# Will this change to a Trainium2 kernel pass its check?

The kernel runs 4 model parts in a row (aimv2, gmlpb, mamba370, rnnt) on the 8 cores of one Trainium2 chip. It is written with Tile and Bass and kept as a source tree under src/, which a build step joins into one file. The check builds it, runs it in the instruction-level simulator with the race detector on, and compares the outputs with a reference. The source before the change passes.

## The change

~~~diff
--- a/src/common/pe.py
+++ b/src/common/pe.py
@@ -13,8 +13,8 @@
         return k.dve(k.nc.vector.tensor_copy(out, view))
     tiles = view.shape[1]
     for t in range(tiles):
-        last = k.nc.vector.tensor_scalar(out[:, t, :], view[:, t, :], cols[:, t:t + 1], cols[:, tiles + t:tiles + t + 1], ALU.mult, ALU.add)
-    return k.dve(last)
+        c = k.dve(k.nc.vector.tensor_scalar(out[:, t, :], view[:, t, :], cols[:, t:t + 1], cols[:, tiles + t:tiles + t + 1], ALU.mult, ALU.add))
+    return c
 class Feed:
     def __init__(self, *pieces):
         self.queue = list(pieces)
--- a/src/gmlpb/dense_in.py
+++ b/src/gmlpb/dense_in.py
@@ -20,13 +20,13 @@
     return flip_out(k, k["ghT"][:], view, c, column(k, "gmlpb_g_a0", 8))
 def second_half(k, ready, banks):
     nc, pe, act = k.nc, k.pe, k.act
-    k.dve.hold(nc.tensor, ready)
     done = []
     for j in range(3):
         ps = banks[j]
         (name, c0, n), = _weight(k, HALF + 512 * j, 512)
         k.stream.ready(nc.tensor, name)
         for kt in range(4):
+            k.dve.hold(nc.tensor, ready - 3 + kt)
             nc.tensor.matmul(ps[0:ABC, :], k["ghT"][:, kt, :], k[name][:, kt, c0:c0 + n], start=kt == 0, stop=False)
         c = pe(nc.tensor.matmul(ps[0:ABC, :], k["ones"][32:33, 0:ABC], k["brow"][32:33, 512 * j:512 * j + 512], start=False, stop=True))
         pe.hold(nc.scalar, c)
--- a/src/gmlpb/plan.py
+++ b/src/gmlpb/plan.py
@@ -13,7 +13,7 @@
     "gxn": (W + 50976, [ABC, DIM], BF16),
     "ghT": (W + 52000, [128, 4, ABC], BF16),
     "gstats": (W + 52768, [ABC, 32], F32),
-    "gv": (W + 52896, [ABC, HALF], F32),
+    "gv": (W + 52896, [ABC, HALF], BF16),
     "send3_0": (W + 52896, [ABC, CORES, ABC], BF16),
     "send3_1": (W + 54432, [ABC, CORES, ABC], BF16),
     "prod": (W + 55968, [ABC, 16, ABC], BF16),
--- a/src/rnnt/mlp.py
+++ b/src/rnnt/mlp.py
@@ -53,11 +53,10 @@
     view = ps[:, 0:256].rearrange("p (h j t) -> p j h t", h=2, j=4)
     pe.hold(nc.vector, c)
     for j in range(4):
-        last = nc.vector.tensor_scalar(k["rhT"][:, j], view[:, j], g[:, j:j + 1], b[:, j:j + 1], ALU.mult, ALU.add)
-    return dve(last)
+        c = dve(nc.vector.tensor_scalar(k["rhT"][:, j], view[:, j], g[:, j:j + 1], b[:, j:j + 1], ALU.mult, ALU.add))
+    return c
 def up(k, ready):
     nc, pe, act, dve, bias = k.nc, k.pe, k.act, k.dve, column(k, "rnnt_b_mup", 16)
-    dve.hold(nc.tensor, ready)
     k.stream.ready(nc.tensor, "rup0", "rup1", "rdn0", "rdn1")
     done = []
     for g in range(4):
@@ -65,6 +64,7 @@
         for i in range(4):
             f = 4 * g + i
             for kt in range(4):
+                dve.hold(nc.tensor, ready - 3 + kt)
                 last = nc.tensor.matmul(bank[:, 64 * i:64 * i + 64], k[f"rup{f // 8}"][:, kt, 128 * (f % 8):128 * (f % 8) + 128], k["rhT"][:, kt], start=kt == 0, stop=kt == 3)
         c = pe(last)
         out = k["rhid"][:, 4 * g:4 * g + 4, :]
~~~

## Review

The change has flip_out with cols and the rnnt norm increment dve after each of four slices, splits waits, and makes gv BF16. Which lines surround flip_out in src/common/pe.py, and who calls dve there?

~~~text
$ cat -n src/common/pe.py | sed -n '1,60p'
1	from src.common.dims import ALU, BF16
2	def mm(k, out, lhsT, rhs, start, stop=False):
3	    return k.nc.tensor.matmul(out, lhsT, rhs, start=start, stop=stop, skip_group_check=True)
4	def flip(k, bank, src, n, tiles, width=128):
5	    step = 1024 // tiles
6	    ps = bank[:].bitcast(BF16).rearrange("p (t n) -> p t n", n=step)
7	    for t in range(tiles):
8	        last = k.nc.tensor.transpose(ps[0:width, t, 0:n], src[:, width * t:width * t + width], k["ident"][0:n, 0:n])
9	    return ps[0:width, :, 0:n], k.pe(last)
10	def flip_out(k, out, view, count, cols=None):
11	    k.pe.hold(k.nc.vector, count)
12	    if cols is None:
13	        return k.dve(k.nc.vector.tensor_copy(out, view))
14	    tiles = view.shape[1]
15	    for t in range(tiles):
16	        last = k.nc.vector.tensor_scalar(out[:, t, :], view[:, t, :], cols[:, t:t + 1], cols[:, tiles + t:tiles + t + 1], ALU.mult, ALU.add)
17	    return k.dve(last)
18	class Feed:
19	    def __init__(self, *pieces):
20	        self.queue = list(pieces)
21	    def add(self, *pieces):
22	        self.queue += pieces
23	    def take(self, n=1):
24	        for i in range(n):
25	            while self.queue:
26	                try:
27	                    next(self.queue[0])
28	                    break
29	                except StopIteration:
30	                    self.queue.pop(0)
31	            else:
32	                return i
33	        return n
34	    def drain(self):
35	        while self.take():
36	            pass
37	def warm(k, bank, n, columns=512):
38	    for _ in range(n):
39	        last = k.nc.tensor.matmul(bank[:, 0:columns], k["ones"][:], k["ones"][:, 0:1].to_broadcast([128, columns]), start=True, stop=True)
40	    return k.pe(last)
~~~

What does src/gmlpb/dense_in.py do with gv, ghT and the count called ready?

~~~text
$ cat -n src/gmlpb/dense_in.py | sed -n '1,60p'
1	from src.common.dims import ABC, ACT, ALU
2	from src.common.pe import flip, flip_out
3	from src.common.norms import row_stats, rstd
4	from src.common.vectors import column
5	from src.gmlpb.config import DIM, HALF, TILE, U_GROUPS
6	def _weight(k, f, n):
7	    out = []
8	    while n:
9	        step = min(n, 1024 - f % 1024)
10	        out.append((f"win{f // 1024}", f % 1024, step))
11	        f, n = f + step, n - step
12	    return out
13	def norm_in(k, ready, banks):
14	    nc, dve, act = k.nc, k.dve, k.act
15	    x, st, xn = k["y0_0"], k["gstats"], k["gxn"]
16	    act.hold(nc.vector, row_stats(k, st, x, ABC, 1, [(dve, ready)]))
17	    c = dve(nc.vector.tensor_scalar(xn[:], x[:, 0:DIM], st[:, 0:1], st[:, 2:3], ALU.subtract, ALU.mult))
18	    dve.hold(nc.tensor, c)
19	    view, c = flip(k, banks[0], xn[:], ABC, 4)
20	    return flip_out(k, k["ghT"][:], view, c, column(k, "gmlpb_g_a0", 8))
21	def second_half(k, ready, banks):
22	    nc, pe, act = k.nc, k.pe, k.act
23	    k.dve.hold(nc.tensor, ready)
24	    done = []
25	    for j in range(3):
26	        ps = banks[j]
27	        (name, c0, n), = _weight(k, HALF + 512 * j, 512)
28	        k.stream.ready(nc.tensor, name)
29	        for kt in range(4):
30	            nc.tensor.matmul(ps[0:ABC, :], k["ghT"][:, kt, :], k[name][:, kt, c0:c0 + n], start=kt == 0, stop=False)
31	        c = pe(nc.tensor.matmul(ps[0:ABC, :], k["ones"][32:33, 0:ABC], k["brow"][32:33, 512 * j:512 * j + 512], start=False, stop=True))
32	        pe.hold(nc.scalar, c)
33	        done.append(act(nc.scalar.activation(k["gv"][:, 512 * j:512 * j + 512], ps[0:ABC, :], ACT.Gelu_apprx_tanh)))
34	    return done
35	def norm_second(k, done):
36	    nc, act, dve = k.nc, k.act, k.dve
37	    v, st = k["gv"], k["gstats"]
38	    for j in range(3):
39	        act.hold(nc.vector, done[j])
40	        dve(nc.vector.bn_stats(st[:, 8 + 6 * j:14 + 6 * j], v[:, 512 * j:512 * j + 512]))
41	    dve.hold(nc.vector)
42	    return dve(nc.vector.bn_aggr(st[:, 0:2], st[:, 8:26]))
43	def rstd_second(k, ready):
44	    st = k["gstats"]
45	    return rstd(k, st[:, 2:3], st[:, 1:2], [(k.dve, ready)])
46	def scale_second(k, ready):
47	    nc, dve = k.nc, k.dve
48	    v, vn, st = k["gv"], k["gvn"], k["gstats"]
49	    k.act.hold(nc.vector, ready)
50	    dve(nc.vector.tensor_scalar(vn[:], v[:], st[:, 0:1], st[:, 2:3], ALU.subtract, ALU.mult))
51	    dve.hold(nc.vector)
52	    dve(nc.vector.tensor_tensor(vn[:], vn[:], k["gs"][:], ALU.mult))
53	    dve.hold(nc.vector)
54	    return dve(nc.vector.tensor_tensor(vn[:], vn[:], k["bs"][:], ALU.add))
55	def first_half(k, banks):
56	    nc, pe, out = k.nc, k.pe, []
57	    for g, (u0, cnt) in enumerate(U_GROUPS):
58	        ps = banks[g]
59	        for i in range(cnt):
60	            f = TILE * (u0 + i)
~~~

Which tensors in src/gmlpb/plan.py lie at the bytes of gv, and what offsets and types do they carry?

~~~text
$ cat -n src/gmlpb/plan.py | sed -n '1,60p'
1	from src.common.arena import EXTRA, RECV
2	from src.common.arena import WORK as W
3	from src.common.dims import ABC, BF16, CORES, F32
4	from src.gmlpb.config import DIM, HALF, T
5	WPP = [W + 12352, W + 13888, W + 16640, W + 18176, *(EXTRA + 1536 * i for i in range(4))]
6	PLAN = {
7	    **{f"wpp{i}": (WPP[i], [ABC, CORES, ABC], BF16) for i in range(8)},
8	    "y1": (W + 15552, [ABC, DIM], BF16),
9	    "wposT": (W + 20480, [ABC, CORES, T], BF16),
10	    "gs": (W + 41728, [ABC, HALF], BF16),
11	    "bs": (W + 44800, [ABC, HALF], BF16),
12	    "brow": (W + 47872, [128, HALF], BF16),
13	    "gxn": (W + 50976, [ABC, DIM], BF16),
14	    "ghT": (W + 52000, [128, 4, ABC], BF16),
15	    "gstats": (W + 52768, [ABC, 32], F32),
16	    "gv": (W + 52896, [ABC, HALF], F32),
17	    "send3_0": (W + 52896, [ABC, CORES, ABC], BF16),
18	    "send3_1": (W + 54432, [ABC, CORES, ABC], BF16),
19	    "prod": (W + 55968, [ABC, 16, ABC], BF16),
20	    "gvn": (W + 59040, [ABC, HALF], BF16),
21	    "uT": (W + 62112, [ABC, 16, ABC], BF16),
22	    "recv2": (RECV + 2560, [ABC, CORES, 192], BF16),
23	    "recv3_0": (RECV + 5632, [ABC, CORES, ABC], BF16),
24	    "recv3_1": (RECV + 7168, [ABC, CORES, ABC], BF16),
25	}
~~~

How does src/rnnt/mlp.py order the rhT writes, the up matmuls and the readers of their counts?

~~~text
$ cat -n src/rnnt/mlp.py | sed -n '1,80p'
1	from src.common.dims import ACT, ALU, BF16
2	from src.common.pe import mm, warm
3	from src.common.norms import rstd
4	from src.common.vectors import column
5	HALF = 30
6	BANK = (7, 0)
7	def residual(k, h, ready):
8	    k.dve.hold(k.nc.tensor, ready)
9	    k.stream.ready(k.nc.tensor, "rwo")
10	    for kt in range(-1, 4):
11	        for j in range(4):
12	            out, cols = k.bank[BANK[h]][32 * j:32 * j + 32, 0:128], slice(128 * j, 128 * j + 128)
13	            if kt < 0:
14	                last = mm(k, out, k["ident"][0:64, HALF * h:HALF * h + 32], k["y2"][:, cols], True)
15	            else:
16	                last = mm(k, out, k["trC"][:, kt, HALF * h:HALF * h + 32], k["rwo"][:, kt, cols], False, kt == 3)
17	    return k.pe(last)
18	def statistics(k, h, count):
19	    nc, dve, x3, st = k.nc, k.dve, k["x3"], k["rstats"]
20	    k.pe.hold(nc.vector, count)
21	    dve(nc.vector.tensor_tensor(x3[:, h, :], k.bank[BANK[h]][:, 0:128], k["bo"][:], ALU.add))
22	    dve.hold(nc.vector)
23	    dve(nc.vector.bn_stats(st[:, 8 + 6 * h:14 + 6 * h], x3[:, h, :]))
24	    dve.hold(nc.vector)
25	    return dve(nc.vector.bn_aggr(st[:, 2 * h:2 * h + 2], st[:, 8 + 6 * h:14 + 6 * h]))
26	def norm(k):
27	    nc, pe, act, dve, st = k.nc, k.pe, k.act, k.dve, k["rstats"]
28	    rows = st[:, 0:4].rearrange("p (h s) -> p s h", s=2)
29	    mean, spread = st[:, 4:6], st[:, 6:8]
30	    warm(k, k.bank[3], 2)
31	    dve.hold(nc.tensor)
32	    c = pe(nc.tensor.matmul(k.bank[1][:, 0:2], k["fold4"][:], rows[:, 0], start=True, stop=True))
33	    warm(k, k.bank[3], 2)
34	    pe.hold(nc.vector, c)
35	    dve(nc.vector.tensor_copy(mean, k.bank[1][:, 0:2]))
36	    dve.hold(nc.vector)
37	    dve(nc.vector.tensor_tensor(spread, rows[:, 0], mean, ALU.subtract))
38	    dve.hold(nc.vector)
39	    dve(nc.vector.tensor_tensor(spread, spread, spread, ALU.mult))
40	    dve.hold(nc.vector)
41	    dve.hold(nc.tensor, dve(nc.vector.tensor_tensor(spread, spread, rows[:, 1], ALU.add)))
42	    c = pe(nc.tensor.matmul(k.bank[1][:, 0:2], k["fold4"][:], spread, start=True, stop=True))
43	    warm(k, k.bank[3], 3)
44	    act.hold(nc.vector, rstd(k, st[:, 20:22], k.bank[1][:, 0:2], [(pe, c)]))
45	    ps = k.bank[7][:].bitcast(BF16)
46	    for h in range(2):
47	        c = dve(nc.vector.tensor_scalar(k["rhn"][:, h, :], k["x3"][:, h, :], st[:, 4 + h:5 + h], st[:, 20 + h:21 + h], ALU.subtract, ALU.mult))
48	        dve.hold(nc.tensor, c)
49	        last = nc.tensor.transpose(ps[:, 128 * h:128 * h + 128], k["rhn"][:, h, :], k["ident"][:])
50	    c = pe(last)
51	    warm(k, k.bank[3], 3)
52	    g, b = column(k, "rnnt_g_m", 4), column(k, "rnnt_b_m", 4)
53	    view = ps[:, 0:256].rearrange("p (h j t) -> p j h t", h=2, j=4)
54	    pe.hold(nc.vector, c)
55	    for j in range(4):
56	        last = nc.vector.tensor_scalar(k["rhT"][:, j], view[:, j], g[:, j:j + 1], b[:, j:j + 1], ALU.mult, ALU.add)
57	    return dve(last)
58	def up(k, ready):
59	    nc, pe, act, dve, bias = k.nc, k.pe, k.act, k.dve, column(k, "rnnt_b_mup", 16)
60	    dve.hold(nc.tensor, ready)
61	    k.stream.ready(nc.tensor, "rup0", "rup1", "rdn0", "rdn1")
62	    done = []
63	    for g in range(4):
64	        bank = k.bank[2 + g]
65	        for i in range(4):
66	            f = 4 * g + i
67	            for kt in range(4):
68	                last = nc.tensor.matmul(bank[:, 64 * i:64 * i + 64], k[f"rup{f // 8}"][:, kt, 128 * (f % 8):128 * (f % 8) + 128], k["rhT"][:, kt], start=kt == 0, stop=kt == 3)
69	        c = pe(last)
70	        out = k["rhid"][:, 4 * g:4 * g + 4, :]
71	        if g % 2:
72	            pe.hold(nc.vector, c)
73	            dve.hold(nc.vector)
74	            dve(nc.vector.tensor_tensor(k["rtmp"][:], bank[:, 0:256].rearrange("p (i t) -> p i t", i=4), bias[:, 4 * g:4 * g + 4].unsqueeze(2).to_broadcast([128, 4, 64]), ALU.add))
75	            dve.hold(nc.vector)
76	            done.append((dve, dve(nc.vector.tensor_scalar(out, k["rtmp"][:], 0.0, None, ALU.max))))
77	        else:
78	            pe.hold(nc.scalar, c)
79	            for i in range(4):
80	                last = nc.scalar.activation(out[:, i], bank[:, 64 * i:64 * i + 64], ACT.Relu, bias=bias[:, 4 * g + i:4 * g + i + 1])
~~~

Which lines of src/ name gv, flip_out, second_half or the class that holds the semaphore counts?

~~~text
$ grep -rnE '"gv"|flip_out|second_half|def hold|class ' src
src/aimv2/norm.py:4:from src.common.pe import flip, flip_out
src/aimv2/norm.py:8:class Norm:
src/aimv2/norm.py:39:            self.drained[i] = (k.dve, flip_out(k, out, self.view, self.turned[i]))
src/aimv2/project.py:2:from src.common.pe import flip, flip_out
src/aimv2/project.py:47:        last = flip_out(k, h2T[:, 4 * n:4 * n + 4, 0:ABC], view, c)
src/aimv2/dense.py:51:        done = dense_in.second_half(k, ready, k.bank[0:3])
src/aimv2/attention.py:9:from src.common.pe import Feed, flip_out, warm
src/aimv2/attention.py:37:                flip_out(k, k["ga"][:].unsqueeze(1), *view)
src/aimv2/scores.py:4:class Scores:
src/aimv2/attend.py:4:class Attend:
src/common/kit.py:4:class Banks:
src/common/kit.py:13:class Kit:
src/common/arena.py:12:class Arena:
src/common/stream.py:4:class Stream:
src/common/lanes.py:1:class Lane:
src/common/lanes.py:12:    def hold(self, engine, count=None):
src/common/lanes.py:17:class Ring:
src/common/vectors.py:4:from src.common.pe import flip, flip_out
src/common/vectors.py:42:    flip_out(k, k["cols"][:].unsqueeze(1), view, c)
src/common/vectors.py:44:    flip_out(k, k["ucols"][:].unsqueeze(1), view, c)
src/common/pe.py:10:def flip_out(k, out, view, count, cols=None):
src/common/pe.py:18:class Feed:
src/gmlpb/dense_in.py:2:from src.common.pe import flip, flip_out
src/gmlpb/dense_in.py:20:    return flip_out(k, k["ghT"][:], view, c, column(k, "gmlpb_g_a0", 8))
src/gmlpb/dense_in.py:21:def second_half(k, ready, banks):
src/gmlpb/dense_in.py:33:        done.append(act(nc.scalar.activation(k["gv"][:, 512 * j:512 * j + 512], ps[0:ABC, :], ACT.Gelu_apprx_tanh)))
src/gmlpb/dense_in.py:37:    v, st = k["gv"], k["gstats"]
src/gmlpb/dense_in.py:48:    v, vn, st = k["gv"], k["gvn"], k["gstats"]
src/gmlpb/plan.py:16:    "gv": (W + 52896, [ABC, HALF], F32),
src/gmlpb/position.py:13:class Turn:
src/mamba370/mix.py:3:class Mix:
src/mamba370/project.py:13:class Project:
src/mamba370/own.py:2:from src.common.pe import flip, flip_out
src/mamba370/own.py:15:    return flip_out(k, k["send4"][:], view, c)
src/rnnt/drive.py:2:from src.common.pe import flip, flip_out, mm
src/rnnt/drive.py:8:    dve.hold(nc.tensor, flip_out(k, xT[:], view, c))
src/build.py:43:class Module:
src/build.py:112:            self.edit(n.lineno, line.index(n.name.encode(), line.index(b"class " if isinstance(n, ast.ClassDef) else b"def ", n.col_offset) + 4), n.name, self.prefix + n.name)
~~~

Hazards: a shared DVE count passed by unrelated increments; ready not being the last of four; the ordering of kt slices; gv as BF16 in bn_stats; bytes of gv, send3 and prod. How does Lane count and hold?

~~~text
$ cat -n src/common/lanes.py | sed -n '1,60p'
1	class Lane:
2	    def __init__(self, tc, name):
3	        self.sem, self.n, self.seen = tc.alloc_semaphore(name), 0, {}
4	    def restart(self):
5	        self.n, self.seen = 0, {}
6	    def __call__(self, inst, by=1):
7	        inst.then_inc(self.sem, by)
8	        self.n += by
9	        return self.n
10	    def dma(self, inst):
11	        return self(inst, 16)
12	    def hold(self, engine, count=None):
13	        count = self.n if count is None else count
14	        if count > self.seen.get(engine.engine, 0):
15	            engine.wait_ge(self.sem, count)
16	            self.seen[engine.engine] = count
17	class Ring:
18	    def __init__(self, items):
19	        self.items, self.turn = list(items), -1
20	        self.credit = [None] * len(self.items)
21	    def take(self, *engines):
22	        self.turn += 1
23	        credit = self.credit[self.turn % len(self.items)]
24	        for lane, count in credit or ():
25	            for engine in engines:
26	                lane.hold(engine, count)
27	        return self.items[self.turn % len(self.items)]
28	    def give(self, *credit):
29	        self.credit[self.turn % len(self.items)] = credit
~~~

The grep showed second_half called in src/aimv2/dense.py at line 51 with ready and banks 0 to 2. Where does ready come from there, and what DVE work stands between?

~~~text
$ cat -n src/aimv2/dense.py | sed -n '1,80p'
1	from src.aimv2.down import first_out, first_sums
2	from src.aimv2.gate_up import gate_up
3	from src.aimv2.project import norm, project
4	from src.common import vectors
5	from src.common.dims import ACT, GELU, LN_EXP, SILU
6	from src.common.pe import warm
7	from src.common.section import finished, section
8	from src.gmlpb import dense_in
9	from src.gmlpb.loads import constants
10	from src.gmlpb.position import Turn
11	from src.mamba370 import weights
12	ISSUE = {1: "down01", 2: "win1", 3: "win0", 5: "wout1"}
13	def dense(k):
14	    nc = k.nc
15	    with section(k, "aimv2_dense"):
16	        added, c = project(k)
17	        k.pe.hold(nc.sync, c)
18	        rows = constants(k, k.io[0])
19	        k.stream.issue("wpg")
20	        turn = Turn(k)
21	        turn.tiles(k.bank[4:6])
22	        ready = norm(k, added, c)
23	        k.stream.take(nc.vector)
24	        nc.scalar.preload_act_table_set(SILU)
25	        for _ in range(2):
26	            copied = turn.copy(nc.scalar, k.act)
27	        def behind(g):
28	            if g == 0:
29	                vectors.turn(k, k.bank[6:8])
30	            if g in ISSUE:
31	                k.stream.issue(ISSUE[g])
32	            if g == 1:
33	                weights.halves(k)
34	            if 2 <= g <= 4:
35	                weights.fold(k, g - 2)
36	        ready = gate_up(k, ready, behind)
37	        nc.scalar.preload_act_table_set(LN_EXP)
38	        k.act(nc.scalar.activation(k["hf"][:], k["hdt"][:, 1, :], ACT.Exp))
39	        copied[0].hold(nc.tensor, copied[1])
40	        k.dve.hold(nc.tensor, ready)
41	        first_sums(k, 0, k.bank[4])
42	        ready = first_out(k, 0, k.bank[4])
43	        turn.tiles([k.bank[b] for b in (5, 7, 3, 6)])
44	        warm(k, k.bank[0], 4)
45	        ready = dense_in.norm_in(k, ready, [k.bank[4]])
46	        nc.scalar.preload_act_table_set(GELU)
47	        for engine, lane in ((nc.scalar, k.act), (nc.scalar, k.act), (nc.vector, k.dve), (nc.vector, k.dve)):
48	            copied = turn.copy(engine, lane)
49	        k.io[0].hold(nc.tensor, rows)
50	        k.io[0].hold(nc.vector, rows)
51	        done = dense_in.second_half(k, ready, k.bank[0:3])
52	        nc.scalar.preload_act_table_set(LN_EXP)
53	        c = dense_in.norm_second(k, done)
54	        ready = dense_in.rstd_second(k, c)
55	        send = dense_in.scale_second(k, ready)
56	        finished(k, "gvn", (k.dve, send))
57	        nc.scalar.preload_act_table_set(GELU)
58	        banks = [k.bank[b] for b in (3, 6, 7, 5)]
59	        copied[0].hold(nc.tensor, copied[1])
60	        k.act.hold(nc.tensor, done[0])
61	        counts = dense_in.first_half(k, banks)
62	        k.act.hold(nc.tensor, done[2])
63	        turn.tiles(k.bank[0:2])
64	        dense_in.gelu_first(k, counts, banks)
65	        for _ in range(2):
66	            turned = turn.copy(nc.vector, k.dve)
67	        last = warm(k, k.bank[4], 14)
68	        finished(k, ["wposT", "bank0", "bank1"], turned, (k.pe, last))
69	        finished(k, "bank2", (k.act, done[2]), (k.pe, last))
~~~

Lane lines 6 to 16 count on one semaphore and skip an already seen count. New hazard: prod no longer shares bytes with gv. dense.py line 15 opens a section and lines 56, 68 and 69 call finished, both imported from src/common/section.py. How does a section order its tensors against neighbours?

~~~text
$ cat -n src/common/section.py | sed -n '1,80p'
1	from contextlib import contextmanager
2	@contextmanager
3	def section(k, name):
4	    for lane in k.lanes:
5	        lane.restart()
6	    k.stream.restart()
7	    k.used, k.early, done = {}, {}, {}
8	    with k.tc.tile_critical(name=name, done=done):
9	        yield
10	        ends = [(lane, lane.n) for lane in k.lanes if lane.n and lane not in k.loose]
11	        for tensor_name, tensor in k.used.items():
12	            for lane, count in k.early.get(tensor_name, ends):
13	                done.setdefault((lane.sem, count), []).append(tensor[:])
14	        for lane in k.lanes:
15	            if lane.n:
16	                done.setdefault((lane.sem, lane.n), [])
17	    k.used = None
18	def finished(k, names, *at):
19	    for n in [names] if isinstance(names, str) else names:
20	        k.early[n] = at
21	def behind(k):
22	    t = k["scrap"]
23	    k.dve(k.nc.vector.memset(t[0:1, 0:1], 0.0))
24	    k.act(k.nc.scalar.copy(t[32:33, 0:1], k["eps"][32:33, :]))
25	    if k.pool.n:
26	        k.pool.hold(k.nc.gpsimd)
27	        k.pool(k.nc.gpsimd.memset(t[64:65, 0:1], 0.0))
~~~

section.py lines 8 to 16 hand used tensors with lane counts to tile_critical. Bytes W + 55968 to W + 59040 leave gv with the change. Which plan lines of src/ place tensors at offsets from WORK?

~~~text
$ grep -rnE '\(W|W \+|W, ' src
src/aimv2/plan.py:7:    "hT": (W, [128, 8, T], BF16),
src/aimv2/plan.py:8:    "wqkv": (W + 20480, [128, 8, 3, 128], BF16),
src/aimv2/plan.py:9:    "qT": (W + 26624, [128, T], BF16),
src/aimv2/plan.py:10:    "kT": (W + 29184, [128, T], BF16),
src/aimv2/plan.py:11:    "v": (W + 31744, [128, 10, 132], BF16),
src/aimv2/plan.py:12:    "garows": (W + 34400, [8, 128], BF16),
src/aimv2/plan.py:13:    "ga": (W + 34400 + 256, [128, 8], F32),
src/aimv2/plan.py:14:    "stats1": (W + 34688, [128, 2, 16], F32),
src/aimv2/plan.py:15:    "junk": (W + 34816, [128, DIM], BF16),
src/aimv2/plan.py:16:    **{f"xn{i}": (W + 36864 + 2048 * i, [128, DIM], BF16) for i in range(XN)},
src/aimv2/plan.py:17:    **{f"xt{i}": (W + 45056 + 2048 * i, [128, DIM], BF16) for i in range(TILES)},
src/aimv2/plan.py:18:    **{f"pT{i}": (W + 38912 + 1024 * i, [128, 512], BF16) for i in range(PT)},
src/aimv2/plan.py:19:    "diag": (W + 47104, [128, 4, 128], BF16),
src/aimv2/plan.py:20:    "nmb0": (W + 48128, [128, 512], BF16),
src/aimv2/plan.py:21:    "nmb1": (W + 49152, [128, 512], BF16),
src/aimv2/plan.py:22:    "mixn": (W + 50176, [128, 4, 128], BF16),
src/aimv2/plan.py:30:    "x1_0": (W, [ABC, DIM], F32),
src/aimv2/plan.py:31:    "x1_1": (W + 4096, [128, 512], F32),
src/aimv2/plan.py:32:    "h2_0": (W + 6144, [ABC, DIM], BF16),
src/aimv2/plan.py:33:    "h2_1": (W + 8192, [128, 512], BF16),
src/aimv2/plan.py:34:    "h2T": (W + 9216, [128, 8, OWN], BF16),
src/aimv2/plan.py:35:    "y0_0": (W + 12352, [ABC, DIM], BF16),
src/aimv2/plan.py:36:    "y0_1": (W + 14400, [128, 512], BF16),
src/aimv2/plan.py:37:    "stats2": (W + 15424, [128, 16], F32),
src/aimv2/plan.py:38:    "hid": (W + 32768, [128, 22, OWN], BF16),
src/aimv2/plan.py:39:    "sg0": (W + 39808, [128, 3, OWN], BF16),
src/aimv2/plan.py:40:    "sg1": (W + 40768, [128, 3, OWN], BF16),
src/aimv2/plan.py:41:    "xo_0": (W + 59136, [ABC, DIM], BF16),
src/aimv2/plan.py:42:    "xo_1": (W + 61184, [128, 512], BF16),
src/aimv2/plan.py:43:    "gm_0": (W + 62208, [ABC, DIM], BF16),
src/aimv2/plan.py:44:    "gm_1": (W + 64256, [128, 512], BF16),
src/gmlpb/plan.py:5:WPP = [W + 12352, W + 13888, W + 16640, W + 18176, *(EXTRA + 1536 * i for i in range(4))]
src/gmlpb/plan.py:7:    **{f"wpp{i}": (WPP[i], [ABC, CORES, ABC], BF16) for i in range(8)},
src/gmlpb/plan.py:8:    "y1": (W + 15552, [ABC, DIM], BF16),
src/gmlpb/plan.py:9:    "wposT": (W + 20480, [ABC, CORES, T], BF16),
src/gmlpb/plan.py:10:    "gs": (W + 41728, [ABC, HALF], BF16),
src/gmlpb/plan.py:11:    "bs": (W + 44800, [ABC, HALF], BF16),
src/gmlpb/plan.py:12:    "brow": (W + 47872, [128, HALF], BF16),
src/gmlpb/plan.py:13:    "gxn": (W + 50976, [ABC, DIM], BF16),
src/gmlpb/plan.py:14:    "ghT": (W + 52000, [128, 4, ABC], BF16),
(93 lines in all)
~~~

The read of src/rnnt/mlp.py left open where ready of up comes from. What does down do with banks?

~~~text
$ cat -n src/rnnt/mlp.py | sed -n '78,101p'
78	            pe.hold(nc.scalar, c)
79	            for i in range(4):
80	                last = nc.scalar.activation(out[:, i], bank[:, 64 * i:64 * i + 64], ACT.Relu, bias=bias[:, 4 * g + i:4 * g + i + 1])
81	            done.append((act, act(last)))
82	    return done
83	def down(k, done):
84	    nc, pe, dve, bank = k.nc, k.pe, k.dve, k.bank[6]
85	    dve(nc.vector.tensor_tensor(k["x3"][:], k["x3"][:], k["bmd"][:].unsqueeze(1).to_broadcast([128, 2, 128]), ALU.add))
86	    for f in range(16):
87	        lane, c = done[f // 4]
88	        lane.hold(nc.tensor, c)
89	        for h in range(2):
90	            for j in range(4):
91	                last = mm(k, bank[32 * j:32 * j + 32, 128 * h:128 * h + 128], k["rhid"][:, f, 32 * h:32 * h + 32], k[f"rdn{f // 8}"][:, f % 8, 128 * j:128 * j + 128],
92	                          f == 0 and h == 0, f == 15 and h == 1)
93	    c = pe(last)
94	    for name in ("rwo", "rup0", "rup1", "rdn0", "rdn1"):
95	        k.stream.release(name, pe, c)
96	    pe.hold(nc.vector, c)
97	    dve.hold(nc.vector)
98	    return dve(nc.vector.tensor_tensor(k["y3"][:], bank[:, 0:256].rearrange("p (h f) -> p h f", h=2), k["x3"][:], ALU.add))
99	def mlp(k, ready):
100	    statistics(k, 1, residual(k, 1, ready))
101	    return down(k, up(k, norm(k)))
~~~

The gv change rests on bn_stats accepting a BF16 input. dense_in.py line 16 calls row_stats from src/common/norms.py, which norm_in feeds with y0_0, placed as BF16 in aimv2/plan.py line 35. Is that input passed unconverted, and who increments dve there?

~~~text
$ cat -n src/common/norms.py | sed -n '1,40p'
1	from src.common.dims import ACT
2	def rstd(k, out, var, ready=()):
3	    nc, act = k.nc, k.act
4	    for lane, count in ready:
5	        lane.hold(nc.scalar, count)
6	    act(nc.scalar.activation(out, var, ACT.Ln, bias=k["eps"][0:out.shape[0], :]))
7	    act.hold(nc.scalar)
8	    return act(nc.scalar.activation(out, out, ACT.Exp, scale=-0.5))
9	def row_stats(k, st, x, n, parts, ready=()):
10	    nc, dve = k.nc, k.dve
11	    for lane, count in ready:
12	        lane.hold(nc.vector, count)
13	    for i in range(parts):
14	        dve(nc.vector.bn_stats(st[0:n, 8 + 6 * i:14 + 6 * i], x[0:n, 512 * i:512 * i + 512]))
15	    dve.hold(nc.vector)
16	    c = dve(nc.vector.bn_aggr(st[0:n, 0:2], st[0:n, 8:8 + 6 * parts]))
17	    return rstd(k, st[0:n, 2:3], st[0:n, 1:2], [(dve, c)])
~~~

mlp.py line 101 passes norm's count straight to up. norms.py line 14 calls bn_stats through row_stats, which norm_in feeds with y0_0. Tolerance stays open. Does the changed kernel pass?

## Verdict

1. Change: flip_out with cols and rnnt norm increment dve after each of four slices; tensor waits become ready - 3 + kt; gv becomes BF16.
2. Slices: before, one wait each covered ghT and rhT. Now the counts are ready - 3 to ready; slice kt is written under ready - 3 + kt and read behind it. Lane (lanes.py 6 to 16) skips only reached counts. In norm the tensor engine's earlier wait ends at ready - 4, so the first new wait is real.
3. Banks: second_half writes 0 to 2, up writes 2 to 5; the three late slices read bank 4 (dense.py 45) or bank 7 (mlp.py 45). Earlier vector work stays covered by ready - 3.
4. Deadlock: stream.ready now precedes the dve wait, but no tensor instruction stood between them.
5. Bytes: gv spans 52896 + 2 x 1536 = 55968, where prod starts. It still shares bytes with send3_0 and send3_1. Used tensors go with lane counts to tile_critical (section.py 8 to 16).
6. Types: bn_stats already reads BF16 y0_0 (dense_in.py 15 to 16, norms.py 14). gvn was BF16 already.
7. Weightiest risk: extra rounding of gv. The tolerance was not read, so this is open; one more BF16 rounding before a BF16 result likely stays within it.

Forecast: passes.

## The check

~~~text
tile_stack_aimv2_gmlpb_mamba370_rnnt.py: 50 modules, 1980 lines
Relative error of output 0 in the simulator: 3.386e-03
Relative error of output 1 in the simulator: 5.365e-03
Relative error of output 2 in the simulator: 7.184e-03
Relative error of output 3 in the simulator: 8.459e-03
1 passed
~~~

## What the pass rests on

The changed kernel passed, with relative errors from 3.386e-03 to 8.459e-03, which closes the tolerance question for these inputs. Safety rests in part on the per-slice count in second_half. If every slice waits just for ready - 3, does the race detector report ghT, or does another check stop first?

In src/gmlpb/dense_in.py the wait for ready - 3 + kt pairs each matmul's read of slice kt of ghT with the vector engine's write of that slice in flip_out. With the count fixed at ready - 3, Lane.hold waits once, for slice 0, and skips the rest as seen. The reads of slices 1 to 3 then have no order after their writes, since the stream wait concerns the weights. The kernel should fail with a RaceCondition on ghT, or with a read of another tensor's bytes if a matmul overtakes a write.

~~~diff
--- a/src/gmlpb/dense_in.py
+++ b/src/gmlpb/dense_in.py
@@ -26,7 +26,7 @@
         (name, c0, n), = _weight(k, HALF + 512 * j, 512)
         k.stream.ready(nc.tensor, name)
         for kt in range(4):
-            k.dve.hold(nc.tensor, ready - 3 + kt)
+            k.dve.hold(nc.tensor, ready - 3)
             nc.tensor.matmul(ps[0:ABC, :], k["ghT"][:, kt, :], k[name][:, kt, c0:c0 + n], start=kt == 0, stop=False)
         c = pe(nc.tensor.matmul(ps[0:ABC, :], k["ones"][32:33, 0:ABC], k["brow"][32:33, 512 * j:512 * j + 512], start=False, stop=True))
         pe.hold(nc.scalar, c)
~~~

The build should succeed and the run should stop with a RaceCondition between the vector write and the tensor read of a slice of ghT after the first; a bad read there is less likely.

~~~text
tile_stack_aimv2_gmlpb_mamba370_rnnt.py: 50 modules, 1980 lines
E   concourse.bass_interp.WorkerRaceCondition: Worker process crashed during simulation: 1 (exit code 1), 2 (exit code 1), 3 (exit code 1), 4 (exit code 1), 5 (exit code 1), 6 (exit code 1), 7 (exit code 1), 8 (exit code 1)
E   Worker 1 raised bass_rust.RaceCondition: Single-core race (core 0)
E   READ(timed_kernel/ghT_1926) without proper synchronization with prior op WRITE(timed_kernel/ghT_1926) which is DVE instruction #142, but this READ is only synchronized with DVE instructions through #141.
E   Prior Instruction I-1929 : DVE TensorScalarPtr out=[dt.bfloat16@timed_kernel/ghT_1926_set+96:[[384, 128], [1, 96]]] in=[dt.bfloat16@bank4_set+256:[[1024, 128], [1, 96]], dt.float32@timed_kernel/cols_1418_set+1:[[72, 128], [1, 1]], dt.float32@timed_kernel/cols_1418_set+5:[[72, 128], [1, 1]]] op0=AluOpType.mult reverse0=False op1=AluOpType.add reverse1=False apply_transpose=False is_tensor_scalar_addr=False is_scalar_tensor_tensor=False is_tensor_tensor_scan=False negate_second_output=False  update:S[dve]++1 layer=timed_kernel
E   Current Instruction I-1944 :  PE Matmult out=[dt.float32@bank0_set:[[512, 96], [1, 512]]] in=[dt.bfloat16@timed_kernel/win1_1549_set+1536:[[4096, 128], [1, 512]], dt.bfloat16@timed_kernel/ghT_1926_set+96:[[384, 128], [1, 96]]] start_tensor_calc=False stop_tensor_calc=False tile_size=(128, 128) tile_position=(0, 0)  layer=timed_kernel
E   Prior WRITE AP: PhysicalAccessPattern(ap=[[384, 128], [1, 96]], offset=96, dtype=dt.bfloat16, dynamic_ap_info=None, memref='timed_kernel/ghT_1926', memsetref='timed_kernel/ghT_1926_set', shape_register=None, bass_ap=None)
E   Current READ AP: PhysicalAccessPattern(ap=[[384, 128], [1, 96]], offset=96, dtype=dt.bfloat16, dynamic_ap_info=None, memref='timed_kernel/ghT_1926', memsetref='timed_kernel/ghT_1926_set', shape_register=None, bass_ap=None)
E   Shadow view of prior WRITE:1289
E   Shadow view of current READ:1289
E   Prior Instruction Traceback:
E     File "test_sim_stack_aimv2_gmlpb_mamba370_rnnt.py", line 1161, in test_tile_stack_aimv2_gmlpb_mamba370_rnnt
E       _rtest()
E     File "test_sim_stack_aimv2_gmlpb_mamba370_rnnt.py", line 867, in test_tile_stack_aimv2_gmlpb_mamba370_rnnt
E       _ret = tile_stack_aimv2_gmlpb_mamba370_rnnt_kernel(tc, ins, outs)
E     File "src/main.py:26, in tile_stack_aimv2_gmlpb_mamba370_rnnt_kernel
E       schedule__run(k)
E     File "src/schedule.py:29, in schedule__run
E       aimv2_dense__dense(k)
E     File "src/aimv2/dense.py:45, in aimv2_dense__dense
E       ready = gmlpb_dense_in__norm_in(k, ready, [k.bank[4]])
E     File "src/gmlpb/dense_in.py:20, in gmlpb_dense_in__norm_in
E       return common_pe__flip_out(k, k["ghT"][:], view, c, common_vectors__column(k, "gmlpb_g_a0", 8))
E     File "src/common/pe.py:16, in common_pe__flip_out
E       c = k.dve(k.nc.vector.tensor_scalar(out[:, t, :], view[:, t, :], cols[:, t:t + 1], cols[:, tiles + t:tiles + t + 1], common_dims__ALU.mult, common_dims__ALU.add))
E   Current Instruction Traceback:
E     File "test_sim_stack_aimv2_gmlpb_mamba370_rnnt.py", line 1161, in test_tile_stack_aimv2_gmlpb_mamba370_rnnt
E       _rtest()
E     File "test_sim_stack_aimv2_gmlpb_mamba370_rnnt.py", line 867, in test_tile_stack_aimv2_gmlpb_mamba370_rnnt
E       _ret = tile_stack_aimv2_gmlpb_mamba370_rnnt_kernel(tc, ins, outs)
E     File "src/main.py:26, in tile_stack_aimv2_gmlpb_mamba370_rnnt_kernel
E       schedule__run(k)
E     File "src/schedule.py:29, in schedule__run
E       aimv2_dense__dense(k)
E     File "src/aimv2/dense.py:51, in aimv2_dense__dense
E       done = gmlpb_dense_in__second_half(k, ready, k.bank[0:3])
E     File "src/gmlpb/dense_in.py:30, in gmlpb_dense_in__second_half
E       nc.tensor.matmul(ps[0:common_dims__ABC, :], k["ghT"][:, kt, :], k[name][:, kt, c0:c0 + n], start=kt == 0, stop=False)
E   caused by RuntimeError: in instruction I-1944: OpDebugInfo(OpDebugInfoData { op_name: None, tensorizer_id: None, filename: Some("tile_stack_aimv2_gmlpb_mamba370_rnnt.py"), lineno: Some(1039), bass_funcname: Some("gmlpb_dense_in__second_half"), kernel_name: Some("test_tile_stack_aimv2_gmlpb_mamba370_rnnt:timed_kernel"), 
E   (The other workers' errors are in this exception's `raised`, and on stderr.)
1 failed
~~~

## Why

In the changed kernel, flip_out in src/common/pe.py increments dve after each of the four ghT writes, and second_half in src/gmlpb/dense_in.py waits for ready - 3 + kt, the count of that slice's write, before the matmul that reads slice kt. With the count fixed at ready - 3, the run stopped with a RaceCondition: the read of the second slice was synchronized with DVE instructions through #141, while its write was #142. The runs do not isolate the like waits on rhT in src/rnnt/mlp.py or the BF16 type of gv; both are in the passing run.

Here, reads of ghT slices held where the tensor engine waited on dve for that slice's write or a later one, and the second slice's read failed where the wait stopped at the first slice's write.

Read before the verdict: src/common/pe.py:1-60, src/gmlpb/dense_in.py:1-60, src/gmlpb/plan.py:1-60, src/rnnt/mlp.py:1-80, src/common/lanes.py:1-60, src/aimv2/dense.py:1-80, src/common/section.py:1-80, src/rnnt/mlp.py:78-101, src/common/norms.py:1-40.
